# Will this change to a Trainium2 kernel pass its check?

The kernel runs 3 model parts in a row (fnetb, mingru, cerebras) on the 8 cores of one Trainium2 chip. It is written with Tile and Bass and kept as a source tree under src/, which a build step joins into one file. The check builds it, runs it in the instruction-level simulator with the race detector on, and compares the outputs with a reference. The source before the change passes.

## The change

~~~diff
--- a/src/common/consts.py
+++ b/src/common/consts.py
@@ -33,7 +33,7 @@
     def __init__(self, env):
         nc, arena = env.nc, env.arena
         self.env = env
-        self.numbers = {engine: engine.partition_id() for engine in (nc.sync, nc.scalar, nc.vector)}
+        self.numbers = {engine: engine.partition_id() for engine in (nc.scalar, nc.vector)}
         self.ident32 = arena.take("const.ident32")
         make_identity(nc, self.ident32[:])
         self.ident = arena.take("const.ident")
@@ -57,6 +57,8 @@
         n = size - first if n is None else n
         return rows[:, start + first : start + first + n]
     def number(self, engine):
+        if engine not in self.numbers:
+            self.numbers[engine] = engine.partition_id()
         return self.numbers[engine]
     def parity(self, engine):
         return self.number(engine) % 2
--- a/src/common/turns.py
+++ b/src/common/turns.py
@@ -1,5 +1,6 @@
 from src.common.env import ACT, ALU, BF16, P
 from src.common.products import every
+SHARE = {6: "dadada", 12: "dadadaddadad"}
 def turn_blocks(env, purpose, turn, blocks):
     rows = blocks[0].shape[0]
     turned = env.arena.bank(purpose, turn, [len(blocks), rows], BF16)
@@ -9,12 +10,12 @@
 def turn_out(env, row, outs, gain, bias=None):
     nc, column = env.nc, env.consts.column
     blocks = len(outs)
-    turned = [env.arena.bank("turn", i, [(blocks + 1) // 2, P], BF16) for i in range(2)]
-    for m, out in enumerate(outs):
-        source = turned[m % 2][:, m // 2, :]
+    turned = [env.arena.bank("turn", i, [SHARE[blocks].count(letter), P], BF16) for i, letter in enumerate("da")]
+    for m, (out, letter) in enumerate(zip(outs, SHARE[blocks], strict=True)):
+        source = turned[letter == "a"][:, SHARE[blocks][:m].count(letter), :]
         nc.tensor.transpose(source, row[:, every(blocks, m)], env.consts.ident[:])
         scale, shift = column(gain, m), column(bias, m) if bias else None
-        if m % 2:
+        if letter == "a":
             nc.scalar.activation(out, source, ACT.Identity, bias=shift if bias else 0.0, scale=scale)
         elif bias:
             nc.vector.tensor_scalar(out, source, scale, shift, ALU.mult, ALU.add)
--- a/src/fnetb/loads.py
+++ b/src/fnetb/loads.py
@@ -10,6 +10,7 @@
     rows = [ins[name].rearrange("(p k) d -> p k d", p=P) for name in ("fnetb_cos_d", "fnetb_sin_d")]
     for i, tile in enumerate(width):
         stream.load(tile, [(tile[:, j], rows[j][:, 2 * i : 2 * i + 2, :]) for j in range(2)])
+    env.consts.number(env.nc.sync)
     env.put(time=time, x=x, width=width, x_own=env.consts.x_own)
 def load_up(env):
     env.put(fnetb_w_up=env.stream.rows("fnetb.w_up", "fnetb_w_m0up"))
--- a/src/mingru/norm_a.py
+++ b/src/mingru/norm_a.py
@@ -2,11 +2,11 @@
 from src.common.halves import OTHER, OWN
 from src.common.norms import rms_columns
 from src.mingru.config import BLOCKS, EPS
-def norm_a(env):
+def norm_a(env, meanwhile):
     h, normed = env.arena.take("mingru.h"), env.arena.take("mingru.normed")
     with env.exchange.open(h[:, OTHER, :]) as port:
         outs = [h[:, OWN, m * P : (m + 1) * P] for m in range(BLOCKS)]
-        rms_columns(env, env.get("y0")[:], normed[:], outs, "mingru_g_a", EPS)
+        rms_columns(env, env.get("y0")[:], normed[:], outs, "mingru_g_a", EPS, meanwhile)
         port.go(port.swap(h[:, OWN, :]))
         port.receive(16)
     env.put(mingru_h=h)
--- a/src/schedule.py
+++ b/src/schedule.py
@@ -64,19 +64,17 @@
     ("f.rows", fnetb_loads.spread_rows),
     ("m.place", lambda env: env.consts.spread_place()),
     ("table", table(ACT.Silu)),
-    ("c.keys", keys_turned(0, "aa")),
     ("f.columns", lambda env: spread_columns(env, 2)),
     ("m.load", mingru_loads.load_up_and_down),
     ("c.load", values_in(5, 9)),
     ("f.norm_b", norm_b),
     ("m.place", lambda env: env.consts.keep_place()),
-    ("warm", warm(8, 1)),
-    ("m.norm_a", mingru_norm_a),
+    ("m.norm_a", lambda env: mingru_norm_a(env, keys_turned(0, "aa"))),
     ("m.scans", scans_and_ends),
     ("m.side", side_branch),
     ("m.weigh", weigh_scans),
+    ("c.bias", cerebras_loads.pick_biases),
     ("c.keys", keys_turned(2, "aaaaaaaa")),
-    ("c.bias", cerebras_loads.pick_biases),
     ("warm", warm(10, 1)),
     ("m.start", start_states),
     ("c.load", keys_in(7, 8)),
~~~

## Review

The change moves the partition_id of nc.sync, splits the "turn" banks unevenly for 12 blocks, and defers key transposes into norm_a. Which order of stages does src/schedule.py give around these?

~~~text
$ cat -n src/schedule.py | sed -n '1,80p'
1	from src.cerebras import loads as cerebras_loads
2	from src.cerebras import norms as cerebras_norms
3	from src.cerebras.down import down as cerebras_down
4	from src.cerebras.finish import finish as cerebras_finish
5	from src.cerebras.up import up as cerebras_up
6	from src.cerebras.cache import load_keys, load_values, turn_keys
7	from src.cerebras.hand_over import hand_over
8	from src.cerebras.mix import mix, weighted_sum
9	from src.cerebras.out_proj import out_proj as cerebras_out
10	from src.cerebras.qkv import query_and_key, value
11	from src.cerebras.scores import clear_spread, new_scores, scores, spread_query
12	from src.cerebras.softmax import softmax, spread_weights
13	from src.common.env import ACT
14	from src.common.outputs import store_columns, store_tokens
15	from src.common.tables import load_table, warm_up
16	from src.common.vectors import spread_columns
17	from src.fnetb import loads as fnetb_loads
18	from src.fnetb.down import down as fnetb_down
19	from src.fnetb.norm_a import norm_a as fnetb_norm_a
20	from src.fnetb.norm_b import norm_b
21	from src.fnetb.transform import mix_time, mix_width, turn_time
22	from src.fnetb.up import up as fnetb_up
23	from src.mingru import loads as mingru_loads
24	from src.mingru.chain import scans_and_ends, start_states
25	from src.mingru.down import down as mingru_down
26	from src.mingru.gate_up import gate_up
27	from src.mingru.norm_a import norm_a as mingru_norm_a
28	from src.mingru.norm_m import norm_m as mingru_norm_m
29	from src.mingru.out_proj import out_proj
30	from src.mingru.recurrence import finish_scans, side_branch, weigh_scans
31	def keys_in(first, last):
32	    return lambda env: load_keys(env, range(first, last))
33	def keys_turned(first, engines):
34	    return lambda env: turn_keys(env, range(first, first + len(engines)), engines)
35	def values_in(first, last):
36	    return lambda env: load_values(env, range(first, last))
37	def hold(mark):
38	    return lambda env: env.stream.hold(mark)
39	def table(function):
40	    return lambda env: load_table(env, function)
41	def warm(products, turn=0):
42	    return lambda env: warm_up(env, products, turn)
43	STAGES = (
44	    ("f.load", fnetb_loads.load_transform),
45	    ("short", lambda env: env.stream.shorten()),
46	    ("f.load", fnetb_loads.load_up),
47	    ("f.load", fnetb_loads.load_down),
48	    ("m.load", mingru_loads.load_gates),
49	    ("warm", warm(36)),
50	    ("f.turn", turn_time),
51	    ("f.mix_time", mix_time),
52	    ("f.mix_width", mix_width),
53	    ("c.load", keys_in(0, 2)),
54	    ("m.load", mingru_loads.load_side_and_out),
55	    ("c.load", keys_in(2, 4)),
56	    ("m.load", mingru_loads.load_gate),
57	    ("c.load", keys_in(4, 7)),
58	    ("f.columns", lambda env: spread_columns(env, 0)),
59	    ("f.columns", lambda env: spread_columns(env, 1)),
60	    ("f.norm_a", fnetb_norm_a),
61	    ("table", table(ACT.Gelu_apprx_tanh)),
62	    ("f.up", fnetb_up),
63	    ("f.down", fnetb_down),
64	    ("f.rows", fnetb_loads.spread_rows),
65	    ("m.place", lambda env: env.consts.spread_place()),
66	    ("table", table(ACT.Silu)),
67	    ("c.keys", keys_turned(0, "aa")),
68	    ("f.columns", lambda env: spread_columns(env, 2)),
69	    ("m.load", mingru_loads.load_up_and_down),
70	    ("c.load", values_in(5, 9)),
71	    ("f.norm_b", norm_b),
72	    ("m.place", lambda env: env.consts.keep_place()),
73	    ("warm", warm(8, 1)),
74	    ("m.norm_a", mingru_norm_a),
75	    ("m.scans", scans_and_ends),
76	    ("m.side", side_branch),
77	    ("m.weigh", weigh_scans),
78	    ("c.keys", keys_turned(2, "aaaaaaaa")),
79	    ("c.bias", cerebras_loads.pick_biases),
80	    ("warm", warm(10, 1)),
~~~

The stage order printed: keys_turned(0, "aa") stood at line 67, before values_in(5, 9) at line 70 and norm_b at line 71; the change puts it inside norm_a at line 74. What do the remaining stages hold, and how are tagged stages run?

~~~text
$ cat -n src/schedule.py | sed -n '80,140p'
80	    ("warm", warm(10, 1)),
81	    ("m.start", start_states),
82	    ("c.load", keys_in(7, 8)),
83	    ("c.load", cerebras_loads.load_q),
84	    ("c.load", cerebras_loads.load_kv),
85	    ("m.finish", finish_scans),
86	    ("m.out", out_proj),
87	    ("hold", hold("m.theirs")),
88	    ("c.keys", keys_turned(10, "aa")),
89	    ("m.norm_m", lambda env: mingru_norm_m(env, keys_turned(12, "aaaa"))),
90	    ("c.load", keys_in(8, 12)),
91	    ("c.load", values_in(0, 5)),
92	    ("c.load", values_in(9, 11)),
93	    ("m.gate_up", gate_up),
94	    ("c.clear", clear_spread),
95	    ("m.down", mingru_down),
96	    ("c.clear", cerebras_norms.clear_slots),
97	    ("c.keys", keys_turned(16, "aaaaa")),
98	    ("c.hand_over", hand_over),
99	    ("c.keys", keys_turned(21, "dad")),
100	    ("warm", warm(24)),
101	    ("c.norm_a", cerebras_norms.norm_a),
102	    ("hold", hold("x")),
103	    ("c.load", values_in(11, 12)),
104	    ("c.load", cerebras_loads.load_out),
105	    ("c.query", query_and_key),
106	    ("c.query", spread_query),
107	    ("c.new", new_scores),
108	    ("table", table(ACT.Exp)),
109	    ("c.scores", lambda env: scores(env, 0)),
110	    ("c.scores", lambda env: scores(env, 1)),
111	    ("c.softmax", lambda env: softmax(env, 0)),
112	    ("hold", hold("scores")),
113	    ("c.load", cerebras_loads.load_up),
114	    ("c.value", value),
115	    ("c.softmax", lambda env: softmax(env, 1)),
116	    ("c.weights", lambda env: spread_weights(env, 0)),
117	    ("c.weights", lambda env: spread_weights(env, 1)),
118	    ("table", table(ACT.Gelu_apprx_tanh)),
119	    ("c.mix", lambda env: weighted_sum(env, 0)),
120	    ("c.mix", lambda env: weighted_sum(env, 1)),
121	    ("c.mix", mix),
122	    ("c.bias", cerebras_loads.spread_bias_down),
123	    ("warm", warm(28)),
124	    ("c.out", cerebras_out),
125	    ("warm", warm(50)),
126	    ("c.norm_m", cerebras_norms.norm_m),
127	    ("hold", hold("x2")),
128	    ("c.load", cerebras_loads.load_down),
129	    ("f.store", lambda env: store_tokens(env, 0, env.get("y0")[:])),
130	    ("m.store", lambda env: store_tokens(env, 1, env.get("y1")[:])),
131	    ("c.up", cerebras_up),
132	    ("c.down", cerebras_down),
133	    ("warm", warm(16)),
134	    ("c.sum", cerebras_finish),
135	    ("c.store", lambda env: store_columns(env, 2, env.get("y2")[:], env.arena.take("cerebras.box"))),
136	)
137	def run(env):
138	    with env.tc.manual_schedule():
139	        for name, stage in STAGES:
140	            with env.nc.named_scope(name):
~~~

How does turn_keys in src/cerebras/cache.py use its banks?

~~~text
$ cat -n src/cerebras/cache.py | sed -n '1,70p'
1	from concourse import bass
2	from src.common.env import ACT, P
3	from src.common.turns import turn_blocks
4	QUADS = 4
5	FULL = 8
6	KEY_CHUNKS = (8, 4)
7	RAW = [("raw_key", 0), ("raw_key", 1), ("raw_key", 2), ("raw_key", 3), ("raw_val", 0), ("raw_val", 1), ("raw_val", 2),
8	       ("raw_key", 0), ("raw_wa", 0), ("raw_wa", 1), ("raw_wa", 2), ("raw_wa", 3)]
9	def one_head(env, source, shared):
10	    parity = env.consts.parity(env.nc.sync)
11	    if shared:
12	        return source[bass.ds(parity * 64, 64), 1:2, :, :].rearrange("n o t e -> (n o) t e")
13	    return source[:, bass.ds(parity * 2, 1), :, :].rearrange("n o t e -> (n o) t e")
14	def load_values(env, chunks):
15	    n = 4 * QUADS
16	    for chunk in chunks:
17	        tile = env.arena.take("cerebras.values", chunk)
18	        env.live.setdefault("values", {})[chunk] = tile
19	        shared = chunk >= FULL
20	        first = n * (chunk - FULL * shared)
21	        head = one_head(env, env.ins["cerebras_v_past"], shared)[first : first + n]
22	        rows = head.rearrange("(g s) (i j) e -> s i g (j e)", s=4, j=4)
23	        env.stream.load(tile, [(tile[s * 32 : (s + 1) * 32].rearrange("p g j e -> p g (j e)"), rows[s]) for s in range(4)])
24	def load_keys(env, chunks):
25	    for chunk in chunks:
26	        name, slot = RAW[chunk]
27	        tile = env.arena.take(f"cerebras.{name}", slot)
28	        env.live.setdefault("raw_keys", {})[chunk] = tile
29	        shared = chunk >= KEY_CHUNKS[0]
30	        head = one_head(env, env.ins["cerebras_k_past"], shared)
31	        if shared:
32	            first = 16 * (chunk - KEY_CHUNKS[0])
33	            pieces = [(tile[h * 64 : (h + 1) * 64], head[:, h * 64 + first : h * 64 + first + 16, :]) for h in range(2)]
34	        else:
35	            pieces = [(tile[:], head[:, 16 * chunk : 16 * (chunk + 1), :])]
36	        env.stream.load(tile, pieces)
37	def turn_keys(env, groups, engines):
38	    keys, raw = env.live.setdefault("keys", {}), env.get("raw_keys")
39	    for group, engine in zip(groups, engines, strict=True):
40	        chunk, half = divmod(group, 2)
41	        head = int(chunk >= KEY_CHUNKS[0])
42	        if head not in keys:
43	            keys[head] = env.arena.take(("cerebras.keys_full", "cerebras.keys_shared")[head])
44	        turned = turn_blocks(env, "keys", group, [raw[chunk][:, 8 * half + t, :] for t in range(8)])
45	        first = 8 * (group - 2 * KEY_CHUNKS[0] * head)
46	        if head:
47	            out = keys[1][:].rearrange("p n (h t) -> p h n t", h=2)[:, :, :, first : first + 8]
48	            source = turned[:].rearrange("p t (h n) -> p h n t", h=2)
49	        else:
50	            out, source = keys[0][:, :, first : first + 8], turned[:].rearrange("p t n -> p n t")
51	        env.nc.vector.tensor_copy(out, source) if engine == "d" else env.nc.scalar.activation(out, source, ACT.Copy)
~~~

The hazards are SHARE lacking a block count, raw or key bytes shared, PSUM banks, and the sync register. SHARE has keys 6 and 12 alone in the change. Where do turn_out, rms_columns, number, parity and partition_id occur in src, so that each block count and each engine can be followed?

~~~text
$ grep -rnE 'turn_out\(|rms_columns\(|\.number\(|\.parity\(|partition_id|\.numbers|turn_blocks\(' src
src/common/consts.py:36:        self.numbers = {engine: engine.partition_id() for engine in (nc.sync, nc.scalar, nc.vector)}
src/common/consts.py:60:        return self.numbers[engine]
src/common/consts.py:62:        return self.number(engine) % 2
src/common/consts.py:66:        number = self.number(env.nc.scalar)
src/common/turns.py:3:def turn_blocks(env, purpose, turn, blocks):
src/common/turns.py:9:def turn_out(env, row, outs, gain, bias=None):
src/common/norms.py:26:def rms_columns(env, row, normed, out, gain, eps, meanwhile=None):
src/common/norms.py:35:    turn_out(env, normed, out, gain)
src/fnetb/norm_a.py:15:        turn_out(env, normed[:], outs, "fnetb_g_a0", "fnetb_b_a0")
src/fnetb/transform.py:9:        ps = turn_blocks(env, "time", i, [time[:, i, every(TIME_BLOCKS, k)] for k in range(TIME_BLOCKS)])
src/mingru/norm_m.py:10:        rms_columns(env, env.get("mingru_x1")[:], normed[:], outs, "mingru_g_m", EPS, meanwhile)
src/mingru/norm_a.py:9:        rms_columns(env, env.get("y0")[:], normed[:], outs, "mingru_g_a", EPS)
src/cerebras/mix.py:25:    parity = env.consts.parity(nc.vector)
src/cerebras/mix.py:30:            t = turn_blocks(env, "mixed", head, [out[:, head, :]])
src/cerebras/cache.py:10:    parity = env.consts.parity(env.nc.sync)
src/cerebras/cache.py:44:        turned = turn_blocks(env, "keys", group, [raw[chunk][:, 8 * half + t, :] for t in range(8)])
src/cerebras/out_proj.py:14:        own = x[:, bass.ds((env.consts.number(nc.vector) % 4) * COLS, COLS)]
src/cerebras/loads.py:7:    full = bass.ds(env.consts.parity(env.nc.sync) * (2 * P), P)
src/cerebras/loads.py:25:    parity = consts.parity(nc.vector)
src/cerebras/norms.py:18:    turn_out(env, normed[:], [h[:, 0, m, :] for m in range(BLOCKS)], "cerebras_g_a", "cerebras_b_a")
src/cerebras/norms.py:20:    own = h[:, 0, :, bass.ds(c.parity(nc.vector) * 64, 64)].rearrange("p m (g c) -> p m g c", g=4)
src/cerebras/norms.py:31:    turn_out(env, normed[:], [h[:, m, :] for m in range(BLOCKS)], "cerebras_g_m", "cerebras_b_m")
~~~

turn_out is reached from src/fnetb/norm_a.py:15, src/common/norms.py:35 and src/cerebras/norms.py:18 and 31; parity of nc.sync from cache.py:10 and loads.py:7. How does src/common/arena.py place tiles and banks?

~~~text
$ cat -n src/common/arena.py | sed -n '1,51p'
1	from math import prod
2	from concourse import bass
3	from src.common.env import BF16, F32, P
4	ZONES = {
5	    "const": (0, 8192),
6	    "key": (8192, 49152),
7	    "val": (57344, 49152),
8	    "wa": (106496, 36864),
9	    "wb": (143360, 36864),
10	    "act": (180224, 30720),
11	    "zero": (210944, 384),
12	}
13	SIZE = {BF16: 2, F32: 4}
14	BANK_BYTES = 2048
15	BANKS = {
16	    "time": (0, 1), "mix": (2, 3, 4), "width": (5, 6),
17	    "columns": (7, 2, 3), "rows": (0, 1), "heads": (6,), "place": (2,),
18	    "turn": (0, 1), "keys": (6, 7, 0, 1),
19	    "up": (0, 1, 2, 3), "gate": (0, 1), "update": (2, 3),
20	    "other": (2, 3), "own": (4, 5),
21	    "query": (0, 1), "key": (4, 5), "new": (6, 7), "scores": (2, 3), "value": (0, 1), "weights": (4, 5),
22	    "attended": (0, 1), "mixed": (6, 7), "out": (0,), "down": (4, 5, 6), "sum": (0,), "bias": (7,), "warm": (7, 1),
23	}
24	class Arena:
25	    def __init__(self, tc, stack, plans):
26	        self.sbuf = stack.enter_context(tc.tile_pool(name="arena", bufs=1))
27	        self.psum = stack.enter_context(tc.tile_pool(name="banks", bufs=1, space=bass.MemoryType.PSUM))
28	        self.small_pool = stack.enter_context(tc.tile_pool(name="small", bufs=2))
29	        self.plan = {f"{layer}.{name}": spec for layer, plan in plans.items() for name, spec in plan.items()}
30	        for name, (zone, at, shape, dtype, *copies) in self.plan.items():
31	            need = prod(shape) * SIZE[dtype] * (copies[0] if copies else 1)
32	            assert at % 32 == 0 and at + need <= ZONES[zone][1], f"{name} does not fit in zone {zone}: {at} + {need}"
33	        self.serial = 0
34	    def label(self, name):
35	        self.serial += 1
36	        return f"{name.replace('.', '_')}_{self.serial}"
37	    def take(self, name, copy=0, parts=P):
38	        zone, at, shape, dtype, *copies = self.plan[name]
39	        assert copy < (copies[0] if copies else 1)
40	        offset = ZONES[zone][0] + at + copy * prod(shape) * SIZE[dtype]
41	        label = self.label(name)
42	        return self.sbuf.tile([parts, *shape], dtype, name=label, tag=label, offset=offset)
43	    def take_all(self, name):
44	        return [self.take(name, i) for i in range(self.plan[name][4])]
45	    def bank(self, purpose, turn=0, shape=(512,), dtype=F32, parts=P):
46	        assert prod(shape) * SIZE[dtype] <= BANK_BYTES
47	        label = self.label(f"ps_{purpose}")
48	        bank = BANKS[purpose][turn % len(BANKS[purpose])]
49	        return self.psum.tile([parts, *shape], dtype, name=label, tag=label, offset=bank * BANK_BYTES)
50	    def small(self, tag, shape, dtype=F32, parts=P):
51	        return self.small_pool.tile([parts, *shape], dtype, name=tag, tag=tag)
~~~

turn_keys takes cerebras.keys_full by name, and load_keys takes the raw slots by name. Where does src/cerebras/plan.py place those, and who shares the space?

~~~text
$ cat -n src/cerebras/plan.py | sed -n '1,44p'
1	from src.cerebras.config import BLOCKS, COLS, CORE_HIDDEN, HALF_WIDTH, HIDDEN_BLOCKS, WIDTH
2	from src.common.env import BF16, F32
3	STATS = 12
4	PLAN = {
5	    "keys_full": ("key", 0, [128, 128], BF16),
6	    "keys_shared": ("key", 32768, [64, 128], BF16),
7	    "raw_key": ("key", 32768, [16, 128], BF16, 4),
8	    "raw_val": ("val", 36864, [16, 128], BF16, 3),
9	    "raw_wa": ("wa", 18432, [16, 128], BF16, 4),
10	    "values": ("val", 0, [4, 4, 128], BF16, 12),
11	    "w_q": ("wa", 0, [BLOCKS, 256], BF16),
12	    "w_k": ("wa", 6144, [BLOCKS, 256], BF16),
13	    "w_v": ("wa", 12288, [BLOCKS, 256], BF16),
14	    "w_up": ("wa", 18432, [4, CORE_HIDDEN], BF16, BLOCKS // 4),
15	    "w_down": ("wa", 0, [2, WIDTH], BF16, HIDDEN_BLOCKS // 2),
16	    "spread_q": ("wb", 0, [6144], BF16),
17	    "spread_p0": ("wb", 12288, [4096], BF16),
18	    "spread_p1": ("wb", 20480, [2048], BF16),
19	    "w_o": ("wb", 24576, [BLOCKS, COLS], BF16),
20	    "head_bias": ("const", 6144, [2, 2], F32),
21	    "head_rows": ("const", 6176, [2, 128], BF16),
22	    "x": ("act", 0, [HALF_WIDTH], BF16),
23	    "normed": ("act", 21504, [WIDTH], BF16),
24	    "q": ("act", 3072, [2, 128], BF16),
25	    "k": ("act", 3584, [2, 128], BF16),
26	    "v": ("act", 4096, [2, 128], F32),
27	    "scratch": ("act", 5120, [128], F32),
28	    "h": ("act", 6144, [2, BLOCKS, 128], BF16),
29	    "weights": ("act", 12288, [4, 4, 32], BF16, 2),
30	    "mix": ("act", 14336, [2, 128], BF16),
31	    "mix_turned": ("act", 14848, [COLS], BF16),
32	    "all_mix": ("act", 15360, [8, COLS], BF16),
33	    "x2": ("act", 18432, [COLS], F32),
34	    "x2_short": ("act", 19200, [COLS + STATS], BF16),
35	    "all_x2": ("act", 19616, [8, COLS + STATS], BF16),
36	    "normed_m": ("act", 22912, [WIDTH], BF16),
37	    "h_m": ("act", 6144, [BLOCKS, 128], BF16),
38	    "hidden": ("act", 9216, [HIDDEN_BLOCKS, 128], BF16),
39	    "parts": ("act", 10752, [8, COLS], BF16),
40	    "partial": ("act", 26112, [WIDTH], BF16),
41	    "y": ("act", 3456, [COLS], BF16),
42	    "box": ("act", 19584, [8, COLS], BF16),
43	    "bias_down": ("const", 6720, [COLS], F32),
44	}
~~~

The plan puts keys_full in zone key at 0 with 32768 bytes and raw_key from 32768; take gives each tile a fixed offset. mingru.h and mingru.normed are taken in norm_a before the moved key transposes. Which offsets does src/mingru/plan.py give them?

~~~text
$ cat -n src/mingru/plan.py | sed -n '1,33p'
1	from src.common.env import BF16, F32
2	from src.mingru.config import BLOCKS, HALF_HIDDEN, HALF_INNER, HIDDEN_BLOCKS, INNER_BLOCKS, WIDTH
3	SCAN = [INNER_BLOCKS, 2, 128]
4	PLAN = {
5	    "w_f": ("wa", 0, [3, HALF_INNER], BF16, BLOCKS // 3),
6	    "w_u": ("wa", 9216, [3, HALF_INNER], BF16, BLOCKS // 3),
7	    "w_y": ("wa", 18432, [3, HALF_INNER], BF16, BLOCKS // 3),
8	    "w_o": ("wa", 27648, [3, WIDTH], BF16, INNER_BLOCKS // 3),
9	    "w_gate": ("wb", 0, [3, HALF_HIDDEN], BF16, BLOCKS // 3),
10	    "w_up": ("wb", 12288, [3, HALF_HIDDEN], BF16, BLOCKS // 3),
11	    "w_down": ("wb", 24576, [4, WIDTH], BF16, HIDDEN_BLOCKS // 4),
12	    "keep": ("val", 0, SCAN, F32),
13	    "feed": ("val", 6144, SCAN, F32),
14	    "prefix": ("val", 12288, SCAN, F32),
15	    "side": ("val", 0, SCAN, BF16),
16	    "trail": ("val", 3072, SCAN, BF16),
17	    "products": ("const", 7648, [3, INNER_BLOCKS], F32),
18	    "lasts": ("const", 7744, [3, INNER_BLOCKS], F32),
19	    "ends": ("const", 7840, [2, INNER_BLOCKS], F32),
20	    "all_ends": ("const", 7904, [4, 2 * INNER_BLOCKS], F32),
21	    "start": ("const", 8096, [2, INNER_BLOCKS], F32),
22	    "normed": ("act", 0, [WIDTH], BF16),
23	    "h": ("act", 3072, [2, WIDTH], BF16),
24	    "mine": ("act", 12288, [WIDTH], BF16),
25	    "theirs": ("act", 15360, [WIDTH], BF16),
26	    "sum": ("act", 18432, [WIDTH], F32),
27	    "normed_m": ("act", 1536, [WIDTH], BF16),
28	    "h_m": ("act", 24576, [WIDTH], BF16, 2),
29	    "hidden": ("act", 6144, [HIDDEN_BLOCKS, 128], BF16, 2),
30	    "mine_m": ("act", 13824, [WIDTH], BF16),
31	    "theirs_m": ("act", 16896, [WIDTH], BF16),
32	    "y": ("act", 29184, [WIDTH], BF16),
33	}
~~~

The partition_id of nc.sync is read in load_transform in the change. What stands before that line in src/fnetb/loads.py?

~~~text
$ cat -n src/fnetb/loads.py | sed -n '1,22p'
1	from src.common.env import P
2	from src.common.vectors import spread_row
3	def load_transform(env):
4	    take, ins, stream = env.arena.take, env.ins, env.stream
5	    time, x, width = take("fnetb.time"), env.arena.take_all("fnetb.x"), env.arena.take_all("fnetb.width")
6	    stream.load(time, [(time[:, i, :], ins[name][:, :]) for i, name in enumerate(("fnetb_cos_t", "fnetb_sin_t"))])
7	    rows = ins["fnetb_x"].rearrange("(p k) d -> p k d", p=P)
8	    for i, tile in enumerate(x):
9	        stream.load(tile, [(tile[:], rows[:, 2 * i : 2 * i + 2, :])])
10	    rows = [ins[name].rearrange("(p k) d -> p k d", p=P) for name in ("fnetb_cos_d", "fnetb_sin_d")]
11	    for i, tile in enumerate(width):
12	        stream.load(tile, [(tile[:, j], rows[j][:, 2 * i : 2 * i + 2, :]) for j in range(2)])
13	    env.put(time=time, x=x, width=width, x_own=env.consts.x_own)
14	def load_up(env):
15	    env.put(fnetb_w_up=env.stream.rows("fnetb.w_up", "fnetb_w_m0up"))
16	def load_down(env):
17	    env.put(fnetb_w_down=env.stream.rows("fnetb.w_down", "fnetb_w_m0down"))
18	def spread_rows(env):
19	    gain, bias = env.arena.take("fnetb.gain"), env.arena.take("fnetb.bias")
20	    spread_row(env, "fnetb_g_b0", gain, "rows", 0)
21	    spread_row(env, "fnetb_b_b0", bias, "rows", 1)
22	    env.put(fnetb_gain=gain, fnetb_bias=bias)
~~~

pick_biases now runs before keys_turned(2) and may share PSUM banks with groups 0 to 9. Which tiles and engines does src/cerebras/loads.py use in it?

~~~text
$ cat -n src/cerebras/loads.py | sed -n '1,37p'
1	from concourse import bass
2	from src.common.env import P
3	from src.common.vectors import spread_row, turn_heads
4	def load_projection(env, name):
5	    tile = env.arena.take(f"cerebras.{name}")
6	    rows = env.ins[f"cerebras_{name}"].rearrange("(p k) n -> p k n", p=P)
7	    full = bass.ds(env.consts.parity(env.nc.sync) * (2 * P), P)
8	    env.stream.load(tile, [(tile[:, :, :P], rows[:, :, full]), (tile[:, :, P:], rows[:, :, P : 2 * P])])
9	    env.put(**{f"cerebras_{name}": tile})
10	def load_q(env):
11	    load_projection(env, "w_q")
12	def load_kv(env):
13	    load_projection(env, "w_k")
14	    load_projection(env, "w_v")
15	def load_out(env):
16	    tile = env.arena.take("cerebras.w_o")
17	    env.stream.load(tile, [(tile[:], env.ins["cerebras_w_o"].rearrange("(h p) n -> p h n", p=P))])
18	    env.put(cerebras_w_o=tile)
19	def load_up(env):
20	    env.put(cerebras_w_up=env.stream.rows("cerebras.w_up", "cerebras_w_up"))
21	def load_down(env):
22	    env.put(cerebras_w_down=env.stream.rows("cerebras.w_down", "cerebras_w_down"))
23	def pick_biases(env):
24	    nc, consts = env.nc, env.consts
25	    parity = consts.parity(nc.vector)
26	    bias, rows = env.arena.take("cerebras.head_bias"), env.arena.take("cerebras.head_rows", parts=1)
27	    heads = turn_heads(env)
28	    nc.vector.tensor_copy(bias[:, :, 0:1], heads[:, :, bass.ds(parity * 2, 1)])
29	    nc.vector.tensor_copy(bias[:, :, 1:2], heads[:, :, 1:2])
30	    three = consts.row("cerebras_b_v")
31	    nc.vector.tensor_copy(rows[:, 0, :], three[:, bass.ds(parity * (2 * P), P)])
32	    nc.vector.tensor_copy(rows[:, 1, :], three[:, P : 2 * P])
33	    env.put(head_bias=bias, head_rows=rows)
34	def spread_bias_down(env):
35	    tile = env.arena.take("cerebras.bias_down")
36	    spread_row(env, "cerebras_b_down", tile, "bias")
37	    env.put(bias_down=tile)
~~~

arena.py gives "columns" the banks 7, 2 and 3, and spread_columns(env, 2) now stands ahead of key groups 0 and 1. Which bank does each call of src/common/vectors.py take, which engine reads it, and which block counts does it hold for SHARE?

~~~text
$ cat -n src/common/vectors.py | sed -n '1,66p'
1	from types import SimpleNamespace
2	from src.common.env import ACT, BF16, P
3	from src.common.products import every
4	COLUMNS = (
5	    ("fnetb_g_a0", 6), ("fnetb_b_a0", 6), ("fnetb_b_m0up", 12),
6	    ("mingru_g_a", 6), ("mingru_b_u", 6), ("mingru_b_f", 6), ("mingru_g_m", 6),
7	    ("cerebras_g_a", 12), ("cerebras_b_a", 12),
8	    ("cerebras_g_m", 12), ("cerebras_b_m", 12), ("cerebras_b_up", 6),
9	)
10	ROWS = (
11	    ("fnetb_b_m0down", 768), ("mingru_b_o", 768), ("cerebras_b_o", 192), ("cerebras_b_v", 384), ("cerebras_b_down", 192),
12	)
13	HEADS = ("cerebras_b_q", "cerebras_b_k")
14	EARLY_ROWS = (("fnetb_g_b0", 768), ("fnetb_b_b0", 768))
15	CUTS = (0, 3, 7, len(COLUMNS))
16	def count(columns):
17	    return sum(n for _, n in columns)
18	def load_vectors(env, engine):
19	    ins, take = env.ins, env.arena.take
20	    where, loads, tiles = {}, [], []
21	    wide = [(name, n * P) for name, n in COLUMNS]
22	    parts = [(f"const.column_rows_{i}", wide[CUTS[i] : CUTS[i + 1]]) for i in range(3)]
23	    for tile, names in (("const.early_rows", EARLY_ROWS), *parts, ("const.rows", ROWS)):
24	        tile = take(tile, parts=1)
25	        tiles.append(tile)
26	        at = 0
27	        for name, n in names:
28	            loads.append((tile[:, at : at + n], ins[name].rearrange("(o n) -> o n", o=1)))
29	            where[name] = (tile, at, n)
30	            at += n
31	    heads = take("const.heads", parts=6)
32	    loads += [(heads[3 * i : 3 * i + 3, :], ins[name].rearrange("(h e) -> h e", e=P)) for i, name in enumerate(HEADS)]
33	    sem = env.tc.alloc_semaphore("vectors")
34	    with env.tc.tile_critical(done={(sem, 16 * len(loads)): [tile[:] for tile in (*tiles, heads)]}):
35	        for out, in_ in loads:
36	            engine.dma_start(out=out, in_=in_).then_inc(sem, 16)
37	    return SimpleNamespace(where=where, heads=heads, waiting=[])
38	def spread_columns(env, part):
39	    v = env.consts.vectors
40	    first, last = CUTS[part : part + 2]
41	    sums = env.arena.bank("columns", part, [count(COLUMNS[first:last])])
42	    tile = env.arena.take(f"const.columns_{part}")
43	    v.waiting.append((tile, sums))
44	    at = 0
45	    for name, n in COLUMNS[first:last]:
46	        row, begin, size = v.where[name]
47	        for k in range(n):
48	            env.nc.tensor.matmul(sums[:, at + k : at + k + 1], row[:, begin:][:, every(n, k, 0, size)], env.consts.ones[:, :1],
49	                                 start=True, stop=True)
50	        v.where[name] = (tile, at, n)
51	        at += n
52	def keep_columns(env):
53	    tile, sums = env.consts.vectors.waiting.pop(0)
54	    env.nc.vector.tensor_copy(tile[:], sums[:])
55	def turn_heads(env):
56	    turned = env.arena.bank("heads", 0, [2, 3], dtype=BF16)
57	    env.nc.tensor.transpose(turned[:].rearrange("p v h -> p (v h)"), env.consts.vectors.heads[:], env.consts.ident[:6, :6])
58	    return turned
59	def spread_row(env, name, out, purpose, turn=0):
60	    nc = env.nc
61	    n = out.shape[1]
62	    step = 384 if n % 384 == 0 else n
63	    for first in range(0, n, step):
64	        ps = env.arena.bank(purpose, turn, [step])
65	        nc.tensor.matmul(ps[:], env.consts.ones[:], env.consts.row(name, first, step), start=True, stop=True)
66	        nc.scalar.activation(out[:, first : first + step], ps[:], ACT.Copy)
~~~

pick_biases takes heads from PSUM bank 6 on vector. norm_a now passes the key groups as meanwhile within an open exchange. Does src/mingru/norm_m.py run its meanwhile inside an open exchange as well?

~~~text
$ cat -n src/mingru/norm_m.py | sed -n '1,13p'
1	from src.common.env import P
2	from src.common.halves import OTHER, OWN
3	from src.common.norms import rms_columns
4	from src.common.outputs import make_box
5	from src.mingru.config import BLOCKS, EPS
6	def norm_m(env, meanwhile):
7	    h, normed = env.arena.take_all("mingru.h_m"), env.arena.take("mingru.normed_m")
8	    with env.exchange.open(h[OTHER][:], make_box(env, 0)) as port:
9	        outs = [h[OWN][:, m * P : (m + 1) * P] for m in range(BLOCKS)]
10	        rms_columns(env, env.get("mingru_x1")[:], normed[:], outs, "mingru_g_m", EPS, meanwhile)
11	        port.go(port.swap(h[OWN][:]), port.to_box(env.get("y0")[:]))
12	        port.receive(16)
13	    env.put(mingru_h_m=h)
~~~

norm_m.py lines 8 to 10 run a meanwhile inside an open exchange, in the form norm_a now takes. What do the docs say of the order manual_schedule keeps and of partition_id's emission?

~~~text
$ grep -rnE 'partition_id|manual_schedule|done=|program order' docs
(library or docs, not printed)
~~~

docs/trainium-docs/programming-models/02-tile.md line 184 says that within a manual_schedule region without engines=, as at schedule.py:138, every engine issues its instructions as written, and that Tile still adds the waits for the data. How partition_id is lowered was not shown. Does the check agree that the changed kernel passes?

## Verdict

1. The change alters five things: the sync core-number read, the split of turn_out, key groups 0 and 1, pick_biases, and one warm-up.
2. Split: the gains and biases that reach turn_out have 6 blocks in fnetb and mingru and 12 in cerebras (vectors.py:5-8), so SHARE covers the callers. Seven blocks take 7*128*2 = 1792 bytes, under BANK_BYTES 2048. Vector and scalar keep separate banks 0 and 1.
3. Key bytes: chunk 0 lies in raw_key slot 0 until keys_in(7, 8) at schedule.py:82, after norm_a at 74. keys_full occupies key 0 to 32768; mingru's plan places nothing in zone key, and values load into zone val.
4. Banks: groups 0 and 1 take 6 and 7, turn takes 0 and 1. pick_biases takes bank 6 after group 0 and before group 4. In the manual_schedule region each engine issues as written, and Tile adds the waits for the data (02-tile.md:184).
5. Exchange: norm_m.py:8-10 has the same form; port.go still follows the outs, and the number of exchanges is unchanged.
6. Sync number: parity of nc.sync is first used by keys_in (schedule.py:53), after load_transform (44). Its lowering was not read, so this stays open, but likely harmless; it weighs most.
7. The removed warm-up likely affects speed alone. Outcome: passes.

Forecast: passes.

## The check

~~~text
tile_stack_fnetb_mingru_cerebras.py: 50 modules, 1559 lines
Relative error of output 0 in the simulator: 3.581e-03
Relative error of output 1 in the simulator: 6.006e-03
Relative error of output 2 in the simulator: 7.166e-03
1 passed
~~~

## What the pass rests on

The check agreed: 1 passed, with relative errors of 3.581e-03, 6.006e-03 and 7.166e-03. Step 3 rests on raw chunk 0 being turned before keys_in(7, 8) reuses raw_key slot 0 at key 32768, where keys_shared also starts. Does the kernel fail when groups 0 and 1 are turned after group 16 instead?

The order in src/schedule.py guards raw_key slot 0: groups 0 and 1 read chunk 0 in norm_a, before chunk 7 loads into that slot and before keys_shared, also at key 32768, is written. With them after group 20, the load of chunk 7 on nc.sync should wait for transposes that stand behind group 16 on the tensor engine, while group 16 waits for chunk 8, loaded behind chunk 7 on the same queue. That is a cycle, so Tile's scheduler should refuse it as a deadlock.

~~~diff
--- a/src/schedule.py
+++ b/src/schedule.py
@@ -69,7 +69,7 @@
     ("c.load", values_in(5, 9)),
     ("f.norm_b", norm_b),
     ("m.place", lambda env: env.consts.keep_place()),
-    ("m.norm_a", lambda env: mingru_norm_a(env, keys_turned(0, "aa"))),
+    ("m.norm_a", lambda env: mingru_norm_a(env, None)),
     ("m.scans", scans_and_ends),
     ("m.side", side_branch),
     ("m.weigh", weigh_scans),
@@ -93,6 +93,7 @@
     ("m.down", mingru_down),
     ("c.clear", cerebras_norms.clear_slots),
     ("c.keys", keys_turned(16, "aaaaa")),
+    ("c.keys", keys_turned(0, "aa")),
     ("c.hand_over", hand_over),
     ("c.keys", keys_turned(21, "dad")),
     ("warm", warm(24)),
~~~

Tile's scheduler likely reports a deadlock at the build, with a tile slot wait on the chunk 7 load into raw_key slot 0, or on keys_shared, and no core should run.

~~~text
tile_stack_fnetb_mingru_cerebras.py: 50 modules, 1560 lines
E   concourse.bass_interp.DeadlockException: Deadlock detected!
E   Tile cerebras_raw_key_153_2272 (needed by I-5276, InstRemoteWaitInc from src/common/stream.py:18) is waiting for a slot of tag 'cerebras_raw_key_153' (without tag= or offset=, a tile's tag is its name) of pool 'arena' (bufs=1); live tiles on the bytes of that tag's free slots: cerebras_raw_key_42_411.
E   If tiles on the same bytes must be live at the same time, give one of them other bytes, for example with offset= or a larger ring window.
Core 0 deadlocked waiting for tile slot cerebras_raw_key_153_2272 (space=SB, bytes=524288, tag=Some("cerebras_raw_key_153_arena_95")) in I-5276
(cores stuck: [0]; every core's waits and its program are in check.log)
1 failed
~~~

## Why

Key groups 0 and 1 read chunk 0, and RAW in src/cerebras/cache.py gives raw_key slot 0 to chunks 0 and 7. The change turns both groups in norm_a, still ahead of keys_in(7, 8) in src/schedule.py, and the check passed. With both placed after group 20, Tile's scheduler stopped at the build: tile raw_key_153 waited for bytes that the live tile raw_key_42 held. Groups 14 and 15, which read chunk 7, then stood ahead of them, but the message does not print the rest of the cycle. The SHARE split, the later core number of nc.sync, the earlier pick_biases and the removed warm-up were not isolated; they passed together. In these runs, turning groups 0 and 1 before the stage that loads chunk 7 held, and turning them after group 20 deadlocked at the build.

Read before the verdict: src/schedule.py:1-80, src/schedule.py:80-140, src/cerebras/cache.py:1-70, src/common/arena.py:1-51, src/cerebras/plan.py:1-44, src/mingru/plan.py:1-33, src/fnetb/loads.py:1-22, src/cerebras/loads.py:1-37, src/common/vectors.py:1-66, src/mingru/norm_m.py:1-13.
